# Will this change to a Trainium2 kernel pass its check?

The kernel runs 4 model parts in a row (deberta, vae, musicgen, opt350) on the 8 cores of one Trainium2 chip. It is written with Tile and Bass and kept as a source tree under src/, which a build step joins into one file. The check builds it, runs it in the instruction-level simulator with the race detector on, and compares the outputs with a reference. The source before the change passes.

## The change

~~~diff
--- a/src/common/norms.py
+++ b/src/common/norms.py
@@ -25,27 +25,27 @@
         if k:
             each(k - 1)
     each(2 * n - 1)
-def few_columns(kit, v, vb, mean, rstd, out, gain, bias, eps, key):
+def few_columns(kit, ps, scratch, out, gain, bias, eps, key):
     nc = kit.nc
-    _, tiles, cols = v.shape
+    vb, c, mean, rstd = scratch
+    _, tiles, cols = ps.shape
     size = tiles * P
     spread = lambda t: t.unsqueeze(1).to_broadcast([P, tiles, cols])
     wide = lambda t: t.unsqueeze(2).to_broadcast([P, tiles, cols])
-    sums = []
-    for i in range(2):
-        if sums:
-            nc.vector.tensor_scalar_mul(mean, sums[0][:], 1.0 / size)
-            nc.vector.tensor_sub(v, v, spread(mean))
-            nc.vector.tensor_mul(vb, v, v)
-        else:
-            nc.vector.tensor_copy(vb, v)
-        sums.append(kit.bank(key, [P, cols], i=i))
+    def add_up(i):
+        total = kit.bank(key, [P, cols], i=i)
         for k in range(tiles):
-            nc.tensor.matmul(sums[-1][:], kit.ones[:], vb[:, k, :], start=k == 0, stop=k == tiles - 1)
-    nc.vector.tensor_mul(v, v, wide(gain))
-    ln_exp(kit, rstd, sums[1][:], 1.0 / size, eps)
-    nc.vector.tensor_mul(v, v, spread(rstd))
-    nc.vector.tensor_add(out, v, wide(bias))
+            nc.tensor.matmul(total[:], kit.ones[:], vb[:, k, :], start=k == 0, stop=k == tiles - 1)
+        return total[:]
+    nc.vector.tensor_copy(vb, ps)
+    nc.vector.tensor_scalar_mul(mean, add_up(0), 1.0 / size)
+    nc.vector.tensor_sub(c, ps, spread(mean))
+    nc.scalar.activation(vb, c, ACT.Square)
+    total = add_up(1)
+    nc.vector.tensor_mul(c, c, wide(gain))
+    ln_exp(kit, rstd, total, 1.0 / size, eps)
+    nc.vector.tensor_mul(c, c, spread(rstd))
+    nc.vector.tensor_add(out, c, wide(bias))
 def ln_exp(kit, out, x, scale, eps):
     a = kit.nc.scalar
     a.activation(out, x, ACT.Ln, bias=kit.eps[:, eps : eps + 1], scale=scale)
--- a/src/common/order.py
+++ b/src/common/order.py
@@ -11,6 +11,8 @@
 def behind(kit, later, earlier, why="hand order"):
     if earlier is not None and not kit.by_hand:
         _dep(kit, later, earlier, mybir.DependencyClass.NoSync, why)
+def no_wait(kit, later, earlier, why):
+    kit.tc.declare_no_dep(_ins(later), _ins(earlier), reason=why)
 @contextmanager
 def by_hand(kit, *engines):
     e = mybir.EngineType
--- a/src/deberta/qkv.py
+++ b/src/deberta/qkv.py
@@ -21,8 +21,11 @@
             for k in range(KT):
                 self.nc.tensor.transpose(ps[:, k, :], self.kit.state["d_xn"][b][:, k:D:KT], self.kit.ident[:])
             copy = self.nc.scalar.copy if b % 2 else self.nc.vector.tensor_copy
-            copy(self.xT[:, :, 128 * b : 128 * b + 128], ps[:])
-            self.nc.vector.tensor_copy(self.xTq[:, :, 64 * b : 64 * b + 64], ps[:, :, ds(self.kit.pid("vector") // 4 * 64, 64)])
+            whole = copy(self.xT[:, :, 128 * b : 128 * b + 128], ps[:])
+            own = ps[:, :, ds(self.kit.pid("vector") // 4 * 64, 64)]
+            part = self.nc.vector.tensor_copy(self.xTq[:, :, 64 * b : 64 * b + 64], own)
+            if b % 2:
+                order.no_wait(self.kit, part, whole, "both read the bank")
             self.turns += 1
     def keys(self, c0, n, w, bias, i):
         ps = self.kit.bank("d.k", [128, n], i=i)
--- a/src/musicgen/ffn.py
+++ b/src/musicgen/ffn.py
@@ -35,7 +35,7 @@
         out = part[:, 4 * half : 4 * half + 4, :].rearrange("p a b -> p (a b)")
         nc.vector.scalar_tensor_tensor(out, x[:, cols], 0.125, ps[:], ALU.mult, ALU.add)
     (st["m_parts"],) = kit.post.scatter("m_part", (part[:], "R p S c -> S p R c"))
-    warm.up(kit, "m.warm", 6, 1)
+    warm.up(kit, "m.warm", 12, 1)
 def finish(kit):
     nc, total = kit.nc, kit.sb("m_sum")
     ps = kit.bank("m.sum", [128, 128])
--- a/src/opt350/attention.py
+++ b/src/opt350/attention.py
@@ -59,24 +59,26 @@
     meanwhile()
     warm.up(kit, "o.warm", 5)
     return mixes
-def layer_norm(kit, i, v, out, gain, bias):
-    scratch = kit.sb("o_ln", copy=i)
-    norms.few_columns(
-        kit, v[:], kit.sb("o_vb", copy=i)[:], scratch[:, 0, :], scratch[:, 1, :], out[:],
-        VECS.span(kit, gain, KT), VECS.span(kit, bias, KT), EPS, "o.ln",
-    )
+def begin(kit, ps, x, row):
+    nc = kit.nc
+    nc.tensor.matmul(ps[:].rearrange("p k c -> p (k c)"), kit.ident[:], x[:].rearrange("p k c -> p (k c)"), start=True, stop=False)
+    for f in range(KT):
+        nc.tensor.matmul(ps[:, f, :], row[0:1, 128 * f : 128 * f + 128], kit.ones[0:1, 0:B], start=False, stop=False)
+def layer_norm(kit, i, ps, out, gain, bias):
+    small = kit.sb("o_ln", copy=i)
+    scratch = (kit.sb("o_vb", copy=i)[:], kit.sb("o_v", copy=i)[:], small[:, 0, :], small[:, 1, :])
+    norms.few_columns(kit, ps[:], scratch, out[:], VECS.span(kit, gain, KT), VECS.span(kit, bias, KT), EPS, "o.ln")
 def run(kit, meanwhile):
     nc, st = kit.nc, kit.state
     queries_and_keys(kit)
     mixes = attend(kit, meanwhile)
-    v, x1 = kit.sb("o_v"), kit.sb("o_x1")
-    nc.vector.tensor_add(v[:], st["o_xT"][:], VECS.span(kit, "b_o", KT).unsqueeze(2).to_broadcast([128, KT, B]))
-    ps = kit.bank("o.wo", [128, KT, B])
+    x1 = st["o_x1"] = kit.sb("o_x1")
+    ps, mms = kit.bank("o.wo", [128, KT, B]), []
+    begin(kit, ps, st["o_xT"], st["o_bo"])
     for f in range(KT):
-        mms = accumulate(nc, ps[:, f, :], ((st["o_wo"][:, k, 128 * f : 128 * f + 128], mixes[:, k, :]) for k in range(KT)))
-        if f == 0:
-            kit.mark("o_mix", mms[0])
-    nc.vector.tensor_add(v[:], v[:], ps[:])
-    layer_norm(kit, 0, v, x1, "g_a", "b_a")
-    st["o_x1"] = x1
+        for k in range(KT):
+            w = st["o_wo"][:, k, 128 * f : 128 * f + 128]
+            mms.append(nc.tensor.matmul(ps[:, f, :], w, mixes[:, k, :], start=False, stop=f == k == KT - 1))
+    kit.mark("o_mix", mms[0])
+    layer_norm(kit, 0, ps, x1, "g_a", "b_a")
 
--- a/src/opt350/ffn.py
+++ b/src/opt350/ffn.py
@@ -1,7 +1,7 @@
 from src.common import warm
 from src.common.kit import BF16
 from src.common.matmul import accumulate
-from src.opt350.attention import layer_norm
+from src.opt350.attention import begin, layer_norm
 from src.opt350.config import B, D, FT, KT
 from src.opt350.plan import VECS
 def run(kit):
@@ -19,15 +19,14 @@
     part = kit.sb("o_part")
     nc.vector.tensor_copy(part[:], ps[:])
     (parts,) = kit.post.gather("o_part", (part[:], "R p k c -> S p R k c"))
-    warm.up(kit, "o.warm", 10, 1)
-    v = kit.sb("o_v", copy=1)
-    base = kit.sb("o_v", copy=0)
-    nc.vector.tensor_add(base[:], x1[:], VECS.span(kit, "b_down", KT).unsqueeze(2).to_broadcast([128, KT, B]))
     ps = kit.bank("o.sum", [128, KT, B])
-    accumulate(nc, ps[:], ((kit.ident[:], parts[:, r]) for r in range(8)))
-    nc.vector.tensor_add(v[:], ps[:], base[:])
+    begin(kit, ps, x1, st["o_bdown"])
+    warm.up(kit, "o.warm", 9, 1)
+    flat = ps[:].rearrange("p k c -> p (k c)")
+    for r in range(8):
+        nc.tensor.matmul(flat, kit.ident[:], parts[:, r].rearrange("p k c -> p (k c)"), start=False, stop=r == 7)
     y3T = kit.sb("o_y3T")
-    layer_norm(kit, 1, v, y3T, "g_m", "b_m")
+    layer_norm(kit, 1, ps, y3T, "g_m", "b_m")
     ps = kit.bank("o.y3", [B, D], BF16)
     for k in range(KT):
         nc.tensor.transpose(ps[:, 128 * k : 128 * k + 128], y3T[:, k, :], kit.ident[:])
--- a/src/opt350/load.py
+++ b/src/opt350/load.py
@@ -12,7 +12,7 @@
     return parts
 VECTORS = [vectors(VECS)]
 EARLY = [Load("o_K", cache_parts("opt350_k_past")), Load("o_V", cache_parts("opt350_v_past"))]
-FIRST = [tiles("o_w" + n, "opt350_w_" + n) for n in ("q", "k", "v")] + [row("o_bv", "opt350_b_v"), tiles("o_wo", "opt350_w_o", 4)]
+FIRST = [tiles("o_w" + n, "opt350_w_" + n) for n in ("q", "k", "v")] + [row("o_bo", "opt350_b_o"), row("o_bdown", "opt350_b_down"), row("o_bv", "opt350_b_v"), tiles("o_wo", "opt350_w_o", 4)]
 LATE = [tiles("o_up", "opt350_w_up"), tiles("o_down", "opt350_w_down")]
 def constants(kit):
     nc = kit.nc
--- a/src/opt350/plan.py
+++ b/src/opt350/plan.py
@@ -3,7 +3,7 @@
 from src.common.vectors import Pack, whole
 from src.opt350.config import B, D, FF, FT, KT
 VECS = Pack("o_vecs", "d_ffn", "end", [whole(k, "opt350_b_" + k, 1) for k in ("q", "k")] + [whole("b_up", "opt350_b_up", FT)] + [
-    whole(k, "opt350_" + k, KT) for k in ("b_o", "g_a", "b_a", "b_down", "g_m", "b_m")])
+    whole(k, "opt350_" + k, KT) for k in ("g_a", "b_a", "g_m", "b_m")])
 BANKS = {
     "o.vecs": (0,), "o.kT": (6, 7, 0), "o.xT": (0,), "o.qkv": (1, 2, 3), "o.s": (4,), "o.pT": (5,), "o.o": (6,), "o.wo": (0,),
     "o.ln": (6, 7), "o.up": (1,), "o.down": (2,), "o.sum": (5,), "o.y3": (3,),
@@ -17,6 +17,8 @@
         Buf("o_up", (KT, FF), BF16, "v_attn", "end"),
         Buf("o_down", (FT, D), BF16, "v_attn", "end"),
         Buf("o_bv", (128,), BF16, "v_c1", "o_qkv"),
+        Buf("o_bo", (D,), BF16, "v_c1", "o_attn"),
+        Buf("o_bdown", (D,), BF16, "v_c1", "end"),
         Buf("o_K", (B, 128), BF16, "d_attn", "m_cross"),
         Buf("o_V", (B, 128), BF16, "d_attn", "o_attn"),
         Buf("o_KT", (B, 129), BF16, "m_self", "o_attn"),
~~~

## Review

The change moves opt350 biases into PSUM matmuls, rewrites few_columns and drops one dependency per odd block in deberta qkv; the bias add moves from the vector engine to the tensor engine. What spans and banks does src/opt350/plan.py give to the opt350 tiles?

~~~text
$ cat -n src/opt350/plan.py | sed -n '1,60p'
1	from src.common.arena import Buf
2	from src.common.kit import BF16, F32
3	from src.common.vectors import Pack, whole
4	from src.opt350.config import B, D, FF, FT, KT
5	VECS = Pack("o_vecs", "d_ffn", "end", [whole(k, "opt350_b_" + k, 1) for k in ("q", "k")] + [whole("b_up", "opt350_b_up", FT)] + [
6	    whole(k, "opt350_" + k, KT) for k in ("b_o", "g_a", "b_a", "b_down", "g_m", "b_m")])
7	BANKS = {
8	    "o.vecs": (0,), "o.kT": (6, 7, 0), "o.xT": (0,), "o.qkv": (1, 2, 3), "o.s": (4,), "o.pT": (5,), "o.o": (6,), "o.wo": (0,),
9	    "o.ln": (6, 7), "o.up": (1,), "o.down": (2,), "o.sum": (5,), "o.y3": (3,),
10	    "o.warm": (1, 4),
11	}
12	def bufs():
13	    cols = (KT, B)
14	    return VECS.bufs() + [
15	        *(Buf("o_w" + n, (KT, 128), BF16, "v_c1", "o_qkv") for n in ("q", "k", "v")),
16	        Buf("o_wo", (KT, D), BF16, "v_c1", "o_attn"),
17	        Buf("o_up", (KT, FF), BF16, "v_attn", "end"),
18	        Buf("o_down", (FT, D), BF16, "v_attn", "end"),
19	        Buf("o_bv", (128,), BF16, "v_c1", "o_qkv"),
20	        Buf("o_K", (B, 128), BF16, "d_attn", "m_cross"),
21	        Buf("o_V", (B, 128), BF16, "d_attn", "o_attn"),
22	        Buf("o_KT", (B, 129), BF16, "m_self", "o_attn"),
23	        Buf("o_Q", (B, 64), BF16, "d_load", "o_attn"),
24	        Buf("o_vs", (128,), BF16, "d_load", "o_attn"),
25	        Buf("o_diag", (B, 2), BF16, "d_load", "o_attn"),
26	        Buf("o_new", (B, 2), BF16, "o_attn", "o_attn"),
27	        Buf("o_xT", cols, BF16, "o_qkv", "end"),
28	        Buf("o_P", (129,), BF16, "o_attn", "o_attn"),
29	        Buf("o_PT", (64,), BF16, "o_attn", "o_attn"),
30	        Buf("o_st", (4,), F32, "o_attn", "o_attn"),
31	        Buf("o_pn", (1,), F32, "o_attn", "o_attn"),
32	        Buf("o_mixT", (B,), BF16, "o_attn", "o_attn"),
33	        Buf("o_mixes", (8, B), BF16, "m_ffn", "o_attn"),
34	        Buf("o_v", cols, F32, "o_attn", "end", copies=2),
35	        Buf("o_vb", cols, BF16, "o_attn", "end", copies=2),
36	        Buf("o_ln", (2, B), F32, "o_attn", "end", copies=2),
37	        Buf("o_x1", cols, BF16, "o_attn", "end"),
38	        Buf("o_hf", (FT, B), F32, "o_attn", "end"),
39	        Buf("o_hid", (FT, B), BF16, "o_attn", "end"),
40	        Buf("o_part", cols, BF16, "o_attn", "end"),
41	        Buf("o_parts", (8, *cols), BF16, "o_attn", "end"),
42	        Buf("o_y3T", cols, BF16, "end", "end"),
43	        Buf("o_y3", (D,), BF16, "end", "end"),
44	    ]
~~~

Plan lines 27 and 34 to 41 keep o_xT, o_v, o_vb, o_ln and o_x1 to phase end; line 8 puts o.wo in bank 0. Hazards: SBUF room and loads for two rows, bank 0 and 5 reuse, PSUM start flags, other few_columns callers, and the dropped deberta dependency. Which files make up src, so that the memory, load and bank code can be found?

~~~text
$ wc -l src/*
    1 src/NAME
  206 src/build.py
   63 src/common/arena.py
   26 src/common/consts.py
   14 src/common/events.py
   63 src/common/exchange.py
   36 src/common/groupnorm.py
   28 src/common/kit.py
    4 src/common/matmul.py
   66 src/common/norms.py
   21 src/common/order.py
   12 src/common/softmax.py
   40 src/common/stream.py
   28 src/common/vectors.py
    5 src/common/warm.py
  132 src/deberta/attention.py
   21 src/deberta/biases.py
   17 src/deberta/config.py
   79 src/deberta/ffn.py
   11 src/deberta/layer.py
   43 src/deberta/load.py
   36 src/deberta/output.py
   56 src/deberta/plan.py
   82 src/deberta/qkv.py
    6 src/main.py
   99 src/musicgen/attention.py
    8 src/musicgen/config.py
   45 src/musicgen/ffn.py
    9 src/musicgen/layer.py
   33 src/musicgen/load.py
   48 src/musicgen/plan.py
   81 src/opt350/attention.py
   10 src/opt350/config.py
   36 src/opt350/ffn.py
   33 src/opt350/load.py
   44 src/opt350/plan.py
   70 src/schedule.py
   88 src/vae/attention.py
    5 src/vae/config.py
   86 src/vae/conv.py
   13 src/vae/layer.py
   33 src/vae/load.py
   49 src/vae/plan.py
 1886 total
~~~

How does src/common/arena.py place tiles and banks?

~~~text
$ cat -n src/common/arena.py | sed -n '1,63p'
1	from dataclasses import dataclass
2	from concourse import mybir
3	import concourse.bass as bass
4	from src.common.kit import P
5	LIMIT = 207 * 1024
6	ALIGN = 64
7	BANK = 2048
8	@dataclass
9	class Buf:
10	    name: str
11	    shape: tuple
12	    dtype: object
13	    first: str
14	    last: str
15	    copies: int = 1
16	    offset: int = -1
17	    def bytes(self):
18	        n = mybir.dt.size(self.dtype)
19	        for d in self.shape:
20	            n *= d
21	        return -(-n // ALIGN) * ALIGN
22	def _first_fit(bufs, at):
23	    placed, offsets = [], {}
24	    for b in bufs:
25	        lo, hi, need = at[b.first], at[b.last], b.bytes() * b.copies
26	        assert lo <= hi, b.name
27	        busy = sorted((offsets[o.name], offsets[o.name] + o.bytes() * o.copies) for o in placed if at[o.first] <= hi and at[o.last] >= lo)
28	        off = 0
29	        for s, e in busy:
30	            if off + need <= s:
31	                break
32	            off = max(off, e)
33	        offsets[b.name] = off
34	        placed.append(b)
35	    return max(offsets[b.name] + b.bytes() * b.copies for b in bufs), offsets
36	def plan(bufs, stages):
37	    at = {s: i for i, s in enumerate(stages)}
38	    size, span = (lambda b: b.bytes() * b.copies), (lambda b: at[b.last] - at[b.first])
39	    keys = [lambda b: (-size(b), at[b.first]), lambda b: (-span(b), -size(b)), lambda b: -size(b) * (1 + span(b)), lambda b: (at[b.first], -size(b))]
40	    top, offsets = min((_first_fit(sorted(bufs, key=k), at) for k in keys), key=lambda r: r[0])
41	    assert top <= LIMIT, f"SBUF plan needs {top} bytes of {LIMIT}"
42	    for b in bufs:
43	        b.offset = offsets[b.name]
44	    return {b.name: b for b in bufs}
45	class Arena:
46	    def __init__(self, tc, sb_pool, ps_pool, table, banks):
47	        self.tc, self.sb_pool, self.ps_pool, self.table, self.banks = tc, sb_pool, ps_pool, table, banks
48	        self.count = 0
49	    def sb(self, name, copy=0, shape=None, dtype=None):
50	        b = self.table[name]
51	        assert copy < b.copies
52	        self.count += 1
53	        return self.sb_pool.tile(
54	            [P, *(shape or b.shape)], dtype or b.dtype, name=f"{name}_{self.count}", offset=b.offset + copy * b.bytes()
55	        )
56	    def bank(self, key, i, shape, dtype):
57	        self.count += 1
58	        return self.ps_pool.tile(list(shape), dtype, name=f"{key}_{self.count}", offset=self.banks[key][i] * BANK)
59	def pools(tc):
60	    return (
61	        tc.tile_pool(name="sb", bufs=1),
62	        tc.tile_pool(name="ps", bufs=1, space=bass.MemoryType.PSUM),
63	    )
~~~

What does src/common/stream.py do to load a row?

~~~text
$ cat -n src/common/stream.py | sed -n '1,40p'
1	from src.common import order
2	class Load:
3	    def __init__(self, buf, parts, key=None):
4	        self.buf, self.parts, self.key = buf, parts, key or buf
5	def tiles(buf, name, k=None):
6	    def parts(ins):
7	        src = ins[name][:, :].rearrange("(k p) n -> p k n", p=128)
8	        step = k or src.shape[1]
9	        return [((slice(None), slice(a, a + step)), src[:, a : a + step]) for a in range(0, src.shape[1], step)]
10	    return Load(buf, parts)
11	def row(buf, name):
12	    return Load(buf, lambda ins: [((slice(0, 1), slice(None)), ins[name][:].rearrange("(a c) -> a c", a=1))])
13	def vectors(pack):
14	    return Load(pack.name + "_rows", pack.parts)
15	RING = 12
16	class Stream:
17	    def __init__(self, kit, loads):
18	        self.kit, self.todo, self.last = kit, list(loads), None
19	        self.sems, self.count = [kit.tc.alloc_semaphore(f"stream{i}") for i in range(RING)], 0
20	    def issue(self, upto, gate=None):
21	        n = [l.key for l in self.todo].index(upto) + 1
22	        for load in self.todo[:n]:
23	            self._load(load, gate)
24	            gate = None
25	        self.todo = self.todo[n:]
26	    def _load(self, load, gate):
27	        kit = self.kit
28	        t = kit.state[load.key] = kit.sb(load.buf)
29	        sem, done = self.sems[self.count % RING], {}
30	        self.count += 1
31	        with kit.tc.tile_critical(name="load_" + load.key, done=done) as section:
32	            parts = load.parts(kit.ins)
33	            for at, src in parts:
34	                kit.nc.sync.dma_start(out=t[at], in_=src).then_inc(sem, 16)
35	            done[(sem, 16 * len(parts))] = [t]
36	        order.after(kit, section, gate, "stream gate")
37	        self.put(section)
38	    def put(self, dma):
39	        order.behind(self.kit, dma, self.last, "stream order")
40	        self.last = dma
~~~

Arena lines 27 to 32 keep tiles of shared stages apart and line 41 checks the limit; stream line 29 takes a ring semaphore per load, so two more loads shift the ring. How does src/deberta/qkv.py allocate the transposed bank, and what comes after the two copies?

~~~text
$ cat -n src/deberta/qkv.py | sed -n '1,80p'
1	from src.common import order, warm
2	from src.common.kit import ALU, BF16, ds
3	from src.common.matmul import accumulate
4	from src.deberta import biases
5	from src.deberta.config import D, KB, KT
6	class Projections:
7	    def __init__(self, kit):
8	        self.kit, self.nc, st = kit, kit.nc, kit.state
9	        self.wq, self.wk, self.wv = st["d_wq"], st["d_wk"], st["d_wv"]
10	        self.xT, self.xTq, self.QT, self.QT2, self.KT, self.V = (kit.sb("d_" + n) for n in ("xT", "xTq", "QT", "QT2", "KT", "V"))
11	        st.update(d_QT=self.QT, d_QT2=self.QT2, d_KT=self.KT, d_V=self.V)
12	        self.turns = 0
13	    def pairs_of_heads(self):
14	        self.wk10, self.wq22 = (self.kit.sb("d_w2", copy=i) for i in range(2))
15	        for at, src in ((0, 64), (64, 0)):
16	            self.nc.vector.tensor_copy(self.wk10[:, :, at : at + 64], self.wk[:, :, src : src + 64])
17	            self.nc.vector.tensor_copy(self.wq22[:, :, at : at + 64], self.wq[:, :, 128:192])
18	    def turn(self, blocks):
19	        for b in blocks:
20	            ps = self.kit.bank("d.xT", [128, KT, 128], BF16, self.turns % 3)
21	            for k in range(KT):
22	                self.nc.tensor.transpose(ps[:, k, :], self.kit.state["d_xn"][b][:, k:D:KT], self.kit.ident[:])
23	            copy = self.nc.scalar.copy if b % 2 else self.nc.vector.tensor_copy
24	            copy(self.xT[:, :, 128 * b : 128 * b + 128], ps[:])
25	            self.nc.vector.tensor_copy(self.xTq[:, :, 64 * b : 64 * b + 64], ps[:, :, ds(self.kit.pid("vector") // 4 * 64, 64)])
26	            self.turns += 1
27	    def keys(self, c0, n, w, bias, i):
28	        ps = self.kit.bank("d.k", [128, n], i=i)
29	        accumulate(self.nc, ps[:], ((w[:, k, 0:128], self.xT[:, k, c0 : c0 + n]) for k in range(KT)))
30	        self.nc.scalar.add(self.KT[:, 0, c0 : c0 + n], ps[:], biases.column(self.kit, bias))
31	    def keys_third(self):
32	        w = self.wk[:, :, 128:192]
33	        ps = [self.kit.bank("d.k", [128, 512], i=i) for i in range(2)]
34	        for k in range(KT):
35	            for i in range(2):
36	                out = ps[i][64 * i : 64 * i + 64, :]
37	                self.nc.tensor.matmul(out, w[:, k, :], self.xT[:, k, 512 * i : 512 * i + 512], start=k == 0, stop=k == KT - 1)
38	        bias = biases.column(self.kit, "k2")
39	        for i in range(2):
40	            rows = slice(64 * i, 64 * i + 64)
41	            self.nc.scalar.add(self.KT[rows, 1, 512 * i : 512 * i + 512], ps[i][rows, :], bias[rows, :])
42	        ps = self.kit.bank("d.k", [128, 256])
43	        accumulate(self.nc, ps[0:64, :], ((w[:, k, :], self.xT[:, k, 1024:1280]) for k in range(KT)))
44	        self.nc.scalar.add(self.KT[0:64, 1, 1024:1280], ps[0:64, :], bias[0:64, :])
45	    def queries(self, t, w, bias):
46	        for i, (c0, n) in enumerate(((0, 128), (128, 512))):
47	            ps = self.kit.bank("d.q", [128, n], i=i)
48	            accumulate(self.nc, ps[:], ((w[:, k, 0:128], self.xTq[:, k, c0 : c0 + n]) for k in range(KT)))
49	            self.nc.vector.tensor_scalar(self.QT[:, t, c0 : c0 + n], ps[:], biases.column(self.kit, bias), 0.125, ALU.add, ALU.mult)
50	    def swap(self):
51	        for to, src in ((0, 64), (64, 0)):
52	            self.nc.vector.tensor_copy(self.QT2[to : to + 64, :], self.QT[src : src + 64, 0, :])
53	    def values(self, blocks):
54	        for b in blocks:
55	            ps = self.kit.bank("d.v", [128, 192], i=b % 2)
56	            accumulate(self.nc, ps[:], ((self.xT[:, k, 128 * b : 128 * b + 128], self.wv[:, k, :]) for k in range(KT)))
57	            (self.nc.scalar.copy if b % 2 else self.nc.vector.tensor_copy)(self.V[:, b, :], ps[:])
58	def own_rows_T(kit):
59	    nc, xo = kit.nc, kit.state["d_xo"]
60	    xoT = kit.state["d_xoT"] = kit.sb("d_xoT")
61	    for hf in range(2):
62	        ps = kit.bank("d.v", [128, KT, 80], BF16, hf)
63	        for k in range(KT):
64	            nc.tensor.transpose(ps[:, k, :], xo[0:80, hf, 128 * k : 128 * k + 128], kit.ident[0:80, 0:80])
65	        nc.vector.tensor_copy(xoT[:, :, 80 * hf : 80 * hf + 80], ps[:])
66	def run(kit):
67	    p = Projections(kit)
68	    with order.by_hand(kit, "pe", "dve", "act"):
69	        kit.pid("vector")
70	        warm.up(kit, "d.q", 9)
71	        p.turn(range(KB))
72	        p.pairs_of_heads()
73	        biases.turn(kit)
74	        p.keys(0, 512, p.wk, "k01", 0)
75	        p.keys(512, 512, p.wk10, "k10", 1)
76	        p.keys(1024, 256, p.wk, "k01", 0)
77	        p.queries(0, p.wq, "q01")
78	        p.swap()
79	        p.values(range(KB))
80	        p.queries(1, p.wq22, "q2")
~~~

Which banks and spans do the deberta tiles have?

~~~text
$ cat -n src/deberta/plan.py | sed -n '1,56p'
1	from src.common.arena import Buf
2	from src.common.kit import BF16, F32
3	from src.common.vectors import Pack, whole
4	from src.deberta.config import COLS, D, FF, FT, H, KB, KT, S, T_COLS
5	VECS = Pack("d_vecs", "d_load", "d_out", [
6	    whole("g_a", "deberta_g_a", KT), whole("b_a", "deberta_b_a", KT),
7	    whole("up", "deberta_b_up", FT), whole("g_m", "deberta_g_m", KT), whole("b_m", "deberta_b_m", KT),
8	])
9	BANKS = {
10	    "d.xT": (0, 1, 6), "d.heads": (7,), "d.k": (2, 3), "d.q": (7, 0), "d.v": (4, 5),
11	    "d.score": (0, 3), "d.low": (6,), "d.high": (7,),
12	    "d.wo": (0, 3), "d.ln": (6, 7), "d.down": (0, 1), "d.up": (2, 3, 4, 5),
13	    "d.rows": (5, 6),
14	}
15	def bufs():
16	    return VECS.bufs() + [
17	        Buf("d_heads", (64,), BF16, "d_load", "d_qkv"),
18	        Buf("d_early", (7,), F32, "d_load", "d_attn"),
19	        Buf("d_xn", (D,), BF16, "d_load", "d_qkv", copies=KB),
20	        Buf("d_xT", (KT, S), BF16, "d_load", "d_qkv"),
21	        Buf("d_xTq", (KT, S // 2), BF16, "d_load", "d_qkv"),
22	        Buf("d_wq", (KT, 192), BF16, "d_load", "d_qkv"),
23	        Buf("d_wk", (KT, 192), BF16, "d_load", "d_qkv"),
24	        Buf("d_w2", (KT, 128), BF16, "d_load", "d_qkv", copies=2),
25	        Buf("d_QT2", (640,), BF16, "d_qkv", "d_attn"),
26	        Buf("d_wv", (KT, 192), BF16, "d_load", "d_qkv"),
27	        Buf("d_T", (H, T_COLS), BF16, "d_load", "d_attn"),
28	        Buf("d_xo", (2, D), BF16, "d_load", "d_attn"),
29	        Buf("d_xoT", (KT, COLS), BF16, "d_load", "d_mix"),
30	        Buf("d_QT", (2, 640), BF16, "d_qkv", "d_attn"),
31	        Buf("d_KT", (2, S), BF16, "d_qkv", "d_attn"),
32	        Buf("d_V", (KB, 192), BF16, "d_qkv", "d_attn"),
33	        Buf("d_P", (S,), BF16, "d_attn", "d_attn", copies=3),
34	        Buf("d_neg", (S,), F32, "d_attn", "d_attn", copies=2),
35	        Buf("d_PT", (KB, 128), BF16, "d_attn", "d_attn", copies=4),
36	        Buf("d_st", (4,), F32, "d_attn", "d_attn", copies=4),
37	        Buf("d_send", (8, 2, 80), BF16, "d_attn", "d_mix"),
38	        Buf("d_recv", (8, 2, 80), BF16, "d_load", "d_mix"),
39	        Buf("d_wo", (4, 2, D), BF16, "d_load", "d_mix"),
40	        Buf("d_bo", (D,), BF16, "d_load", "d_mix"),
41	        Buf("d_bdown", (D,), BF16, "d_load", "d_ffn"),
42	        Buf("d_up", (KT, FF), BF16, "d_load", "d_ffn"),
43	        Buf("d_down", (FT, D), BF16, "d_load", "d_ffn"),
44	        Buf("d_v", (KT, COLS), F32, "d_mix", "d_out"),
45	        Buf("d_vb", (KT, COLS), BF16, "d_mix", "d_out"),
46	        Buf("d_sq", (KT, COLS), BF16, "d_mix", "d_out"),
47	        Buf("d_mean", (COLS,), F32, "d_mix", "d_out"),
48	        Buf("d_rstd", (COLS,), F32, "d_mix", "d_out"),
49	        Buf("d_x1", (COLS,), BF16, "d_mix", "d_out", copies=KT),
50	        Buf("d_hid", (FT, COLS), BF16, "d_ffn", "d_ffn"),
51	        Buf("d_yT", (KT, COLS), BF16, "d_ffn", "m_self"),
52	        Buf("d_yn", (D,), BF16, "v_c1", "end"),
53	        Buf("d_ys", (2, D), BF16, "v_c1", "end"),
54	        Buf("d_land", (8, D), BF16, "v_c1", "end"),
55	        Buf("d_tiny", (2, D), BF16, "v_c1", "end"),
56	    ]
~~~

What do the docs say of declare_no_dep and the done counts of tile_critical?

~~~text
$ grep -rnE 'declare_no_dep|tile_critical|done=|same bank|PSUM bank' docs
(library or docs, not printed)
~~~

Docs 02-tile.md line 147 counts done values from the section's entry, so the ring shift does no harm by itself. Line 327 of the same page warns that removing a wait between reads in PSUM can drop others. Do the library's stubs or helpers describe how accesses of a tile are recorded?

~~~text
$ grep -rnE '(#|"""|\.).*(last writer|last_writer|readers|all accessors|DependencyQuery|supersede|PSUM read|reads? (of|in) PSUM|no-dep|RAR|same bank)' lib/concourse
(library or docs, not printed)
~~~

What feeds d_xn in src/deberta/load.py, and can it link the scalar engine to the next transposes?

~~~text
$ cat -n src/deberta/load.py | sed -n '1,43p'
1	import concourse.bass as bass
2	from src.common.kit import ds
3	from src.common.stream import Load, row, tiles, vectors
4	from src.deberta.config import H, KB, T_COLS
5	from src.deberta import biases
6	from src.deberta.plan import VECS
7	def rows_of_x(kit):
8	    nc, x = kit.nc, kit.ins["deberta_x"]
9	    kit.state["d_xn"] = xn = [kit.sb("d_xn", copy=b) for b in range(KB)]
10	    for b in range(KB):
11	        nc.sync.dma_start(out=xn[b][:], in_=x[128 * b : 128 * b + 128, :])
12	def narrow(name):
13	    return lambda ins: [((slice(None),), ins[name][:, :].rearrange("(p k) n -> p k n", k=6))]
14	def skew(kit):
15	    nc, pb = kit.nc, kit.ins["deberta_pos_bias"]
16	    T = kit.state["d_T"] = kit.sb("d_T")
17	    hf = kit.pid("sync") // 4
18	    for h in range(H):
19	        for part, base in ((0, 64), (64, 128)):
20	            row = pb[h, :]
21	            src = bass.AP(row.tensor, row.offset + (part + base) - hf * 64, [[1, 64], [1, T_COLS]])
22	            kit.stream.put(nc.sync.dma_start(out=T[part : part + 64, h, :], in_=src))
23	def own_rows(kit):
24	    nc, x = kit.nc, kit.ins["deberta_x"]
25	    xo = kit.state["d_xo"] = kit.sb("d_xo")
26	    c = kit.pid("sync")
27	    small = (c // 4) * 128 + (c % 4) * 16
28	    for hf in range(2):
29	        kit.stream.put(nc.sync.dma_start(out=xo[0:64, hf, :], in_=x[ds(c * 128 + (256 + 64 * hf), 64), :]))
30	        kit.stream.put(nc.sync.dma_start(out=xo[64:80, hf, :], in_=x[ds(small + 64 * hf, 16), :]))
31	def wo_parts(ins):
32	    src = ins["deberta_w_o"][:, :].rearrange("(g r) n -> r g n", g=4)
33	    return [((slice(0, 128), slice(None), 0), src[0:128]), ((slice(0, 64), slice(None), 1), src[128:192])]
34	FIRST = [Load("d_w" + n, narrow("deberta_w_" + n)) for n in ("k", "q", "v")]
35	LOADS = FIRST + [Load("d_wo", wo_parts), row("d_bo", "deberta_b_o"), tiles("d_up", "deberta_w_up", 1)]
36	LOADS += [tiles("d_down", "deberta_w_down", 6), row("d_bdown", "deberta_b_down"), vectors(VECS)]
37	def run(kit):
38	    biases.load(kit, kit.nc.scalar)
39	    rows_of_x(kit)
40	    kit.stream.issue("d_wv")
41	    skew(kit)
42	    own_rows(kit)
43	    kit.stream.issue("d_vecs_rows")
~~~

Where is d_xn written, and where is few_columns called?

~~~text
$ grep -rnE 'd_xn|start=i|def accumulate|range\(n\)|self\.pid|def pid|few_columns|norms\.rows|ones\b.*=|filler|all_but' src
src/opt350/attention.py:64:    norms.few_columns(
src/deberta/plan.py:19:        Buf("d_xn", (D,), BF16, "d_load", "d_qkv", copies=KB),
src/deberta/attention.py:64:        for _ in range(n):
src/deberta/attention.py:65:            self.kit.nc.tensor.matmul(self.score[0][:, 0:512], self.kit.ones[:], self.kit.filler[:], start=True, stop=True)
src/deberta/attention.py:122:        inputs = [st[n] for n in ("d_QT", "d_QT2", "d_KT", "d_T", "d_V", "d_early")] + [self.kit.anti, self.kit.ident, self.kit.ones, self.kit.filler]
src/deberta/ffn.py:11:    ones, cols = kit.filler[0:1, 0:COLS], lambda f: slice(128 * f, 128 * f + 128)
src/deberta/ffn.py:15:        kit.nc.tensor.matmul(out, row[0:1, cols(f)], ones, start=False, stop=False)
src/deberta/ffn.py:69:        own = [*self.x1, self.up_w, self.down_w, self.hid, *self.acc, self.kit.ident, self.kit.filler, self.kit.state["d_bdown"]]
src/deberta/load.py:9:    kit.state["d_xn"] = xn = [kit.sb("d_xn", copy=b) for b in range(KB)]
src/deberta/qkv.py:22:                self.nc.tensor.transpose(ps[:, k, :], self.kit.state["d_xn"][b][:, k:D:KT], self.kit.ident[:])
src/musicgen/attention.py:15:    norms.rows(kit, x[:, :width], n[:, :width], kit.sb("m_st", copy=i), EPS, kit.state["m_mhalf"][:])
src/common/warm.py:4:    for _ in range(n):
src/common/warm.py:5:        kit.nc.tensor.matmul(ps[:], kit.ones[:], kit.filler[:], start=True, stop=True)
src/common/kit.py:25:    def pid(self, engine):
src/common/consts.py:11:        Buf("c_filler", (512,), BF16, first, last),
src/common/consts.py:18:    names = ("c_ident", "c_anti", "c_ones", "c_ident32", "c_filler", "c_eps")
src/common/consts.py:19:    kit.ident, kit.anti, kit.ones, kit.ident32, kit.filler, kit.eps = (kit.sb(n) for n in names)
src/common/consts.py:20:    nc.vector.memset(kit.filler[:], 1.0)
src/common/matmul.py:1:def accumulate(nc, out, pairs):
src/common/matmul.py:4:    return [nc.tensor.matmul(out, lhsT, rhs, start=i == 0, stop=i == last) for i, (lhsT, rhs) in enumerate(pairs)]
src/common/norms.py:10:            nc.tensor.matmul(total[:], kit.ones[:], x[:, k, :], start=k == 0, stop=k == 2 * n - 1)
src/common/norms.py:28:def few_columns(kit, v, vb, mean, rstd, out, gain, bias, eps, key):
src/common/norms.py:44:            nc.tensor.matmul(sums[-1][:], kit.ones[:], vb[:, k, :], start=k == 0, stop=k == tiles - 1)
~~~

Those lines show whole copies on the scalar engine for odd blocks (qkv line 23) and d_xn filled by DMA (load line 11); a bare grep hit in tile_autobufs.py line 1576 speaks of release edges. Which accesses does a release count?

~~~text
$ cat -n lib/concourse/tile_autobufs.py | sed -n '1560,1600p'
(library or docs, not printed)
~~~

Do the limits in the Tile page around line 327 say more on a removed wait between two PSUM reads?

~~~text
$ cat -n docs/trainium-docs/programming-models/02-tile.md | sed -n '300,332p'
(library or docs, not printed)
~~~

The page's line 327 says a removed wait between PSUM reads can also drop waits of the next tile; the file lines on releases count readers and the writer, which leaves open whether the scalar read still counts.

## Verdict

1. src/deberta/qkv.py line 20 cycles through three banks. For odd b, line 24 reads the bank on the scalar engine and line 25 on the vector engine. The change removes the wait of the second read on the first.
2. Before, the vector read followed the scalar read, so a wait on the vector read covered both. The Tile page (line 327) warns that a declare_no_dep whose instruction reads a tile in PSUM may take off further waits too, those of the next tile on the same bytes included.
3. Banks d.xT are (0, 1, 6), so block 4 overwrites bank 1 of block 1. Its transposes read d_xn, filled by DMA (src/deberta/load.py line 11), and ident; no line read there links them to the scalar copy. Likely they wait for the vector read alone and race with the scalar read. A note on release edges counts all readers, so this remains open but weighs most.
4. SBUF: o_bo and o_bdown add 2048 bytes each from v_c1; arena lines 27 to 32 keep tiles of shared stages apart and line 41 checks the limit. The total was not summed: open, likely fits.
5. Stream: done counts start at section entry, so the shifted ring of 12 is likely harmless.
6. Banks: o.wo (0) and o.sum (5) differ from o.warm (1, 4). Start, bias and sum matmuls follow one another in traced order.
7. few_columns is called at attention line 64 alone.

Forecast: data race.

## The check

~~~text
tile_stack_deberta_vae_musicgen_opt350.py: 41 modules, 1730 lines
E   concourse.bass_interp.WorkerRaceCondition: Worker process crashed during simulation: 1 (exit code 1), 2 (exit code 1), 3 (exit code 1), 4 (exit code 1), 5 (exit code 1), 6 (exit code 1), 7 (exit code 1), 8 (exit code 1)
E   Worker 1 raised bass_rust.PsumBankConflict: PSUM bank conflict (core 0): DVE READ(d.xT_37_248) and the earlier Activation READ(d.xT_37_248) both use PSUM bank 1, partitions 0-31, and nothing orders them: the earlier instruction is Activation instruction #4 and engine DVE is only synchronized with Activation instructions through #0. Two engines may not access one 2048-byte PSUM bank within the same 32-partition quadrant at the same time, reads included and whether or not their bytes overlap (here partitions 0-127 on Activation and 0-127 on DVE): the bank is one single-ported RAM per partition and the hardware does not arbitrate. On trn2 the NEFF runs to completion and NRT reports TRAINIUM_NC_ERROR_TYPE_PSUM_COLLISION (NRT_EXEC_COMPLETED_WITH_ERR, code 1004), a colliding read can return corrupted data and a colliding Activation or DVE write is mostly dropped; measured for every pairing of a PE write, an Activation read or write and a DVE read or write in one block, clean across quadrants and across banks. Order the two with a semaphore wait, or put them on different banks. (neuron-
E   Prior Instruction I-255 : ACT TensorCopy wait:S[PE_88]>=21 out=[dt.bfloat16@d_xT_29_219_set+128:[[7680, 128], [1280, 6], [1, 128]]] in=[dt.bfloat16@d.xT_37_248_set:[[768, 128], [1, 768]]]  update:S[Activation_88]++1 layer=timed_kernel
E   Current Instruction I-256 : DVE TensorCopy wait:S[PE_88]>=21 out=[dt.bfloat16@d_xTq_30_220_set+64:[[3840, 128], [640, 6], [1, 64]]] in=[dt.bfloat16@d.xT_37_248_set:R[DVE_tmp_7150][[768, 128], [128, 6], [1, 64]]]  update:S[DVE_88]++1 layer=timed_kernel
E   Prior READ AP: PhysicalAccessPattern(ap=[[768, 128], [1, 768]], offset=0, dtype=dt.bfloat16, dynamic_ap_info=None, memref='d.xT_37_248', memsetref='d.xT_37_248_set', shape_register=None, bass_ap=None)
E   Current READ AP: PhysicalAccessPattern(ap=[[768, 128], [128, 6], [1, 64]], offset=0, dtype=dt.bfloat16, dynamic_ap_info=None, memref='d.xT_37_248', memsetref='d.xT_37_248_set', shape_register=None, bass_ap=None)
E   Prior Instruction Traceback:
E     File "test_sim_stack_deberta_vae_musicgen_opt350.py", line 1161, in test_tile_stack_deberta_vae_musicgen_opt350
E       _rtest()
E     File "test_sim_stack_deberta_vae_musicgen_opt350.py", line 867, in test_tile_stack_deberta_vae_musicgen_opt350
E       _ret = tile_stack_deberta_vae_musicgen_opt350_kernel(tc, ins, outs)
E     File "src/main.py:6, in tile_stack_deberta_vae_musicgen_opt350_kernel
E       schedule__run(common_kit__Kit(tc, ins, outs))
E     File "src/schedule.py:39, in schedule__run
E       deberta_layer__start(kit)
E     File "src/deberta/layer.py:5, in deberta_layer__start
E       deberta_qkv__run(kit)
E     File "src/deberta/qkv.py:74, in deberta_qkv__run
E       p.turn(range(deberta_config__KB))
E     File "src/deberta/qkv.py:24, in turn
E       whole = copy(self.xT[:, :, 128 * b : 128 * b + 128], ps[:])
E   Current Instruction Traceback:
E     File "test_sim_stack_deberta_vae_musicgen_opt350.py", line 1161, in test_tile_stack_deberta_vae_musicgen_opt350
E       _rtest()
E     File "test_sim_stack_deberta_vae_musicgen_opt350.py", line 867, in test_tile_stack_deberta_vae_musicgen_opt350
E       _ret = tile_stack_deberta_vae_musicgen_opt350_kernel(tc, ins, outs)
E     File "src/main.py:6, in tile_stack_deberta_vae_musicgen_opt350_kernel
E       schedule__run(common_kit__Kit(tc, ins, outs))
E     File "src/schedule.py:39, in schedule__run
E       deberta_layer__start(kit)
E     File "src/deberta/layer.py:5, in deberta_layer__start
E       deberta_qkv__run(kit)
E     File "src/deberta/qkv.py:74, in deberta_qkv__run
E       p.turn(range(deberta_config__KB))
E     File "src/deberta/qkv.py:26, in turn
E       part = self.nc.vector.tensor_copy(self.xTq[:, :, 64 * b : 64 * b + 64], own)
E   (The other workers' errors are in this exception's `raised`, and on stderr.)
1 failed
~~~

## Finding the cause

The check reported a conflict, though not the one weighed most: the two reads of bank 1 themselves collide, before any next tile is at issue. Does restoring Tile's wait between those reads let the whole changed kernel pass?

The message PsumBankConflict names the tile d.xT_37_248 in PSUM bank 1: the scalar engine's TensorCopy I-255 (src/deberta/qkv.py line 24) and the vector engine's TensorCopy I-256 (line 26) both read it, both wait only for S[PE_88] >= 21, and nothing orders them. For odd b the whole copy is on the scalar engine and the part copy is on the vector engine. Both cover partitions 0-127, so they share quadrants of one single-ported bank, where two engines may not read at the same time. Tile's dependency had made the vector copy wait for the scalar copy. The added order.no_wait(self.kit, part, whole, "both read the bank") took that wait off, with the helper no_wait in src/common/order.py. That two accesses are both reads does not make them safe in PSUM.

~~~diff
--- a/src/common/order.py
+++ b/src/common/order.py
@@ -11,8 +11,6 @@
 def behind(kit, later, earlier, why="hand order"):
     if earlier is not None and not kit.by_hand:
         _dep(kit, later, earlier, mybir.DependencyClass.NoSync, why)
-def no_wait(kit, later, earlier, why):
-    kit.tc.declare_no_dep(_ins(later), _ins(earlier), reason=why)
 @contextmanager
 def by_hand(kit, *engines):
     e = mybir.EngineType
--- a/src/deberta/qkv.py
+++ b/src/deberta/qkv.py
@@ -21,11 +21,9 @@
             for k in range(KT):
                 self.nc.tensor.transpose(ps[:, k, :], self.kit.state["d_xn"][b][:, k:D:KT], self.kit.ident[:])
             copy = self.nc.scalar.copy if b % 2 else self.nc.vector.tensor_copy
-            whole = copy(self.xT[:, :, 128 * b : 128 * b + 128], ps[:])
+            copy(self.xT[:, :, 128 * b : 128 * b + 128], ps[:])
             own = ps[:, :, ds(self.kit.pid("vector") // 4 * 64, 64)]
-            part = self.nc.vector.tensor_copy(self.xTq[:, :, 64 * b : 64 * b + 64], own)
-            if b % 2:
-                order.no_wait(self.kit, part, whole, "both read the bank")
+            self.nc.vector.tensor_copy(self.xTq[:, :, 64 * b : 64 * b + 64], own)
             self.turns += 1
     def keys(self, c0, n, w, bias, i):
         ps = self.kit.bank("d.k", [128, n], i=i)
~~~

The bank conflict should disappear, since the vector copy again waits for the scalar copy. The changes in opt350 and the longer warm-up stay. The kernel likely passes; a second fault in the opt350 part is possible, because the run stopped before it reached that code.

~~~text
tile_stack_deberta_vae_musicgen_opt350.py: 41 modules, 1726 lines
Relative error of output 0 in the simulator: 3.256e-03
Relative error of output 1 in the simulator: 4.112e-03
Relative error of output 2 in the simulator: 4.833e-03
Relative error of output 3 in the simulator: 1.130e-02
1 passed
~~~

The fix was run again with one part left out at a time (lines of the changed kernel):
- src/common/order.py:14: not needed, the check passes without it.
- src/deberta/qkv.py:24: not needed, the check passes without it.
- src/deberta/qkv.py:26: needed, the last part left.

What is left of the fix, which passes:

~~~diff
--- a/src/deberta/qkv.py
+++ b/src/deberta/qkv.py
@@ -23,9 +23,7 @@
             copy = self.nc.scalar.copy if b % 2 else self.nc.vector.tensor_copy
             whole = copy(self.xT[:, :, 128 * b : 128 * b + 128], ps[:])
             own = ps[:, :, ds(self.kit.pid("vector") // 4 * 64, 64)]
-            part = self.nc.vector.tensor_copy(self.xTq[:, :, 64 * b : 64 * b + 64], own)
-            if b % 2:
-                order.no_wait(self.kit, part, whole, "both read the bank")
+            self.nc.vector.tensor_copy(self.xTq[:, :, 64 * b : 64 * b + 64], own)
             self.turns += 1
     def keys(self, c0, n, w, bias, i):
         ps = self.kit.bank("d.k", [128, n], i=i)
~~~

## Why

In src/deberta/qkv.py, each odd block's transposed bank, tile d.xT, is read by a scalar copy into xT and by a vector copy into xTq. The change's order.no_wait call removed the wait between them. The first check stopped with PsumBankConflict on bank 1: I-255 and I-256 both waited only for S[PE_88] >= 21, and nothing ordered the two reads. With that call gone and the rest of the change kept, the check passed.

The verdict slipped at step 3: it weighed most a later block's transposes overwriting the bank during the scalar read, and forecast a data race. The reported conflict was between the two reads themselves.

In these runs, two engines' reads of one d.xT bank failed with their wait removed and passed with Tile's ordering left in place.

Read before the verdict: src/opt350/plan.py:1-60, src/common/arena.py:1-63, src/common/stream.py:1-40, src/deberta/qkv.py:1-80, src/deberta/plan.py:1-56, src/deberta/load.py:1-43, lib/concourse/tile_autobufs.py:1560-1600, docs/trainium-docs/programming-models/02-tile.md:300-332.
